# Will this change to a Trainium2 kernel pass its check?

The kernel runs 3 model parts in a row (ast, sdxl, stablelm) on the 8 cores of one Trainium2 chip. It is written with Tile and Bass and kept as a source tree under src/, which a build step joins into one file. The check builds it, runs it in the instruction-level simulator with the race detector on, and compares the outputs with a reference. The source before the change passes.

## The change

~~~diff
--- a/src/ast/attention.py
+++ b/src/ast/attention.py
@@ -18,7 +18,7 @@
     tally.wait(nc.vector, mark)
     bias, banks = p.wide_of("b_o", i), k.arena.banks[4:6]
     seeds = [seed(k, bank, n, (0, p.x[:, at : at + n], bias[:, at : at + n])) for (_, _, at, n), bank in zip(PIECES, banks)]
-    k.stream.window(10, k.exchange.left("mix_last"))
+    k.stream.window(19, k.exchange.left("mix_last"))
     filler()
     project(k, p, f"ast{i}_o", p.mix_in, PIECES, banks, seeds, HEADS.phases(p.got), meanwhile)
 
--- a/src/ast/config.py
+++ b/src/ast/config.py
@@ -4,6 +4,7 @@
 CHUNKS = 6
 OWN_BLOCKS = 12
 DOWN = 6
+UP = 3
 PIECES = (("", 0, 0, 384), ("", 384, 384, 384))
 NORM_BANKS = ((0, 2, False), (2, 3, True), (3, 5, False), (5, 6, True))
 EPS = 1e-5
--- a/src/ast/layer.py
+++ b/src/ast/layer.py
@@ -28,7 +28,7 @@
         else:
             qkv(k, p, i, x, lambda: (memory.turn(k, sdxl), k.warm(2, k.arena.banks[2])))
         v_bias = lambda u, i=i: p.cols.by_layer("b_v", i, u)[:HEAD]
-        attend(k, p, HEADS, window=31, v_bias=v_bias)
+        attend(k, p, HEADS, windows=(22, 0), v_bias=v_bias)
         if i == 0:
             more_loads()
             out(k, p, i, lambda: k.warm(4, k.arena.banks[3]), lambda: k.warm(2, k.arena.banks[3]))
--- a/src/ast/mlp.py
+++ b/src/ast/mlp.py
@@ -1,4 +1,4 @@
-from src.ast.config import CHUNKS, DOWN, EPS, NORM_BANKS, OWN_BLOCKS, PIECES
+from src.ast.config import CHUNKS, DOWN, EPS, NORM_BANKS, OWN_BLOCKS, PIECES, UP
 from src.common.dims import OWN, P
 from src.common.mlp import Mlp, Norm, hid_ready, hidden, seeds, share
 from src.common.residual import accumulate, settle
@@ -16,7 +16,8 @@
         bias=lambda name, m: cols.get(("b_up", i), m),
         wide=(f"b_down{i}", p.wide_of("b_down", i)),
         norm=norm,
-        entry=lambda name, m: (f"ast{i}_up", m, m == OWN_BLOCKS - 1),
+        entry=lambda name, m, j: (f"ast{i}_up{j // UP}", j % UP, m),
+        done=lambda name, m: [f"ast{i}_up{n}" for n in range(CHUNKS // UP) if m == OWN_BLOCKS - 1],
         windows=dict(pair=(21, 29)[i]),
     )
     share(k, p, norm, p.x, filler)
--- a/src/ast/plan.py
+++ b/src/ast/plan.py
@@ -1,4 +1,4 @@
-from src.ast.config import CHUNKS, DOWN, HEADS, LAYERS, OWN_BLOCKS, WIDTH
+from src.ast.config import CHUNKS, DOWN, HEADS, LAYERS, OWN_BLOCKS, UP, WIDTH
 from src.common.heads import HeadRows, V_COLS
 from src.common.arena import KEPT, KEPT_PLAN, SHARED, SHARED_PLAN
 from src.common.consts import Columns
@@ -50,8 +50,8 @@
         of = lambda key: k.ins[f"ast_w_{key}"][i]
         out.append(Entry(f"ast{i}_kq", CHUNKS, Grouped(of("k"), GROUP), Grouped(of("q"), GROUP)))
         out.append(Entry(f"ast{i}_v", CHUNKS, Grouped(of("v"), GROUP)))
-        out.append(Entry(f"ast{i}_up", CHUNKS, rows(of("up"), 0, CHUNKS)))
         out.append(Entry(f"ast{i}_o", CHUNKS, HeadRows(of("o"), HEADS)))
+        out += [Entry(f"ast{i}_up{n}", UP, rows(of("up"), UP * n, UP)) for n in range(CHUNKS // UP)]
         out += [Entry(f"ast{i}_down{n}", DOWN, rows(of("down"), DOWN * n, DOWN)) for n in range(OWN_BLOCKS // DOWN)]
     return out
 class Plan:
@@ -87,5 +87,5 @@
         first = [Side("x", lambda: k.side("x", self.x_in[:], k.ins["ast_x"][:, :]), 1536)]
         w = weights(k)
         wide = [Side(f"ast_wide{i}{key}", lambda i=i, key=key: self.load_wide(k, i, (key,)), 1536) for i in range(LAYERS) for key in WIDE_KEYS]
-        return first + w[0:4] + wide[0:2] + w[4:8] + memory + w[8:10] + wide[2:4] + w[10:]
+        return first + w[0:3] + wide[0:2] + w[3:9] + memory + w[9:10] + wide[2:4] + w[10:]
 
--- a/src/common/attend.py
+++ b/src/common/attend.py
@@ -1,18 +1,18 @@
 from src.common.dims import ACTF, ALU, AXIS, BF16, DIE, HEAD, P, SCALE, UNIT
 from src.common.heads import by_chunk, mix_plan
 from src.common.tally import Slot
-def attend(k, p, heads, window, before=None, gelu=True, v_bias=None):
+def attend(k, p, heads, windows, before=None, gelu=True, v_bias=None):
     ex, nc = k.exchange, k.nc
     att = Attention(k, heads, p)
-    k.stream.ahead = 4
-    k.stream.window(window, ex.left("v"))
-    k.stream.ahead = 3
+    k.stream.window(windows[0], ex.left("v"))
     def after_unit(u):
         ex.drain("k0", "k", "v")
         for tally in (k.act, k.dve):
             tally.wait(nc.gpsimd, tally.at)
         last = u == heads.units - 1
         ex.send(heads.arrival(u), mix_plan(heads, u, p.mixT, p.mix_in), distances=range(DIE))
+        if u == 0:
+            k.stream.window(windows[1], (k.pe, k.pe.at + 8))
         if last:
             n = ex.sent("past").at // 8
             ex.send("past", lambda me, to: [(k.ident[:32, 0:1], k.token[:, n : n + 1])], distances=(DIE,))
--- a/src/common/mlp.py
+++ b/src/common/mlp.py
@@ -6,9 +6,9 @@
         self.eps, self.gain, self.shift, self.banks = eps, gain, shift, banks
         self.groups, self.lands_on, self.layer_norm = groups, lands_on, layer_norm
 class Mlp:
-    def __init__(self, layer, chunks, blocks, gated, bias, wide, norm, entry, windows):
+    def __init__(self, layer, chunks, blocks, gated, bias, wide, norm, entry, done, windows):
         self.layer, self.chunks, self.blocks, self.gated = layer, chunks, blocks, gated
-        self.bias, self.wide, self.groups, self.norm, self.entry, self.windows = bias, wide, norm.groups, norm, entry, windows
+        self.bias, self.wide, self.groups, self.norm, self.entry, self.done, self.windows = bias, wide, norm.groups, norm, entry, done, windows
         self.width = chunks * P
 def share(k, p, c, x, filler=None, buffer=None):
     nc, ex = k.nc, k.exchange
@@ -36,6 +36,9 @@
     tally, mark = p.x_mark
     tally.wait(k.nc.vector, mark)
     return [seed(k, bank, n, (0, p.x[:, at : at + n], c.wide[1][:, at : at + n])) for (_, _, at, n), bank in zip(pieces, banks)]
+def weights(k, c, name, m, j):
+    entry, chunk, block = c.entry(name, m, j)
+    return k.stream.use(entry)[:, chunk, block * P : (block + 1) * P]
 def hidden(k, p, c, between={}):
     nc, banks = k.nc, k.arena.banks
     unit, p.hid_marks = 0, {}
@@ -47,12 +50,10 @@
         tally.wait(nc.tensor, mark)
         for m, i in first:
             bank = banks[len(names) * m + i]
-            entry, block, _ = c.entry(names[i], m)
-            w = k.stream.use(entry)
             if n == 0:
                 bank.claim(nc.tensor)
             ins = nc.tensor.matmul(
-                bank.ap[:, :OWN], lhsT=w[:, j, block * P : (block + 1) * P], rhs=p.hT_all[:, 0, j, :], start=n == 0, stop=n == len(p.h_ready) - 1
+                bank.ap[:, :OWN], lhsT=weights(k, c, names[i], m, j), rhs=p.hT_all[:, 0, j, :], start=n == 0, stop=n == len(p.h_ready) - 1
             )
             if n == len(p.h_ready) - 1:
                 together[m, i] = k.pe.tick(ins)
@@ -72,8 +73,6 @@
             out = p.hid[:, m, cols]
             for i, name in enumerate(names):
                 bank = banks[(len(names) * unit + i) % 6]
-                entry, block, last = c.entry(name, m)
-                w = k.stream.use(entry)
                 if slots == (0,) and (m, i) in together:
                     mark = together[m, i]
                 else:
@@ -81,14 +80,15 @@
                     for j in range(c.chunks):
                         ins = nc.tensor.matmul(
                             bank.ap[:, : n * OWN].rearrange("p (r n) -> p r n", r=n),
-                            lhsT=w[:, j, block * P : (block + 1) * P],
+                            lhsT=weights(k, c, name, m, j),
                             rhs=p.hT_all[:, slots[0] : slots[-1] + 1, j, :],
                             start=j == 0,
                             stop=j == c.chunks - 1,
                         )
                     mark = k.pe.tick(ins)
-                if last and slots is c.groups[-1][0]:
-                    k.stream.release(entry, mark)
+                if slots is c.groups[-1][0]:
+                    for entry in c.done(name, m):
+                        k.stream.release(entry, mark)
                 bias, src = c.bias(name, m), bank.ap[:, : n * OWN]
                 if i == 0:
                     act = p.acts[unit % 2] if c.gated else None
--- a/src/sdxl/layer.py
+++ b/src/sdxl/layer.py
@@ -9,7 +9,7 @@
     p.x_mark = x_mark
     qkv(k, p, y0)
     gather()
-    attend(k, p, HEADS, window=39, before=lambda: memory.send(k, p), gelu=False)
+    attend(k, p, HEADS, windows=(13, 13), before=lambda: memory.send(k, p), gelu=False)
 def rest(k, p, y0, after_share, steps, meanwhile):
     p.load_wide(k, ("b_co", "b_down"))
     memory.clear_q2(k, p)
--- a/src/sdxl/mlp.py
+++ b/src/sdxl/mlp.py
@@ -24,7 +24,8 @@
         bias=lambda name, m: cols.get(f"b_{name}", m),
         wide=("sdxl_b_down", p.wide_of("b_down")),
         norm=norm,
-        entry=lambda name, m: (f"sdxl_{name}{m // 5}", m % 5, m % 5 == 4),
+        entry=lambda name, m, j: (f"sdxl_{name}{m // 5}", j, m % 5),
+        done=lambda name, m: [f"sdxl_{name}{m // 5}"] if m % 5 == 4 else [],
         windows={"die": 34, 25: 25},
     )
     tally, mark = p.got["past"]
--- a/src/sdxl/self_attention.py
+++ b/src/sdxl/self_attention.py
@@ -32,7 +32,7 @@
                 yield a - at, y0[:, a % WRAP : a % WRAP + z - a], bias[:, a:z]
     seeds = [seed(k, bank, cols, *sources(at, cols)) for (_, _, at, cols), bank in zip(PIECES, banks)]
     k.stream.ahead = 5
-    k.stream.window(52, k.exchange.left("mix_last"))
+    k.stream.window(65, k.exchange.left("mix_last"))
     ex.sent("y0").wait(nc.scalar, ex.sent("y0").at)
     project(k, p, "sdxl_o", p.mix_in, PIECES, banks, seeds, HEADS.phases(p.got))
 
~~~

## Review

The change reshapes weight entries, their release and the stream windows. Which lines of src/ define or call the stream, its windows, its ahead setting, use and release?

~~~text
$ grep -rnE 'stream|\.ahead' src
src/sdxl/self_attention.py:21:    k.stream.window(13, k.exchange.left("die_b"))
src/sdxl/self_attention.py:34:    k.stream.ahead = 5
src/sdxl/self_attention.py:35:    k.stream.window(52, k.exchange.left("mix_last"))
src/sdxl/mlp.py:32:    k.stream.ahead = 4
src/sdxl/mlp.py:37:    k.stream.ahead = 5
src/sdxl/mlp.py:38:    k.stream.window(17, (k.pe, k.pe.at))
src/sdxl/mlp.py:55:                w = k.stream.use(f"sdxl_down{m // 5}")
src/sdxl/mlp.py:74:        k.stream.release(f"sdxl_down{i}")
src/sdxl/plan.py:5:from src.common.stream import Entry, Grouped, Side, rows
src/sdxl/memory.py:40:    w = k.stream.use("sdxl_ck")
src/sdxl/memory.py:49:    k.stream.release("sdxl_ck", m)
src/sdxl/memory.py:56:    w = k.stream.use("sdxl_cv")
src/sdxl/memory.py:61:    k.stream.release("sdxl_cv", m)
src/sdxl/cross_attention.py:13:        w = k.stream.use(f"sdxl_cq{half}")
src/sdxl/cross_attention.py:23:        k.stream.release(f"sdxl_cq{half}", m)
src/sdxl/cross_attention.py:121:    k.stream.window(52)
src/schedule.py:30:        k.stream.add(stream_order(k, a, s, q))
src/schedule.py:31:        k.stream.window(9)
src/schedule.py:62:    print("loads outside the windows:", k.stream.late)
src/schedule.py:63:def stream_order(k, a, s, q):
src/common/core.py:4:from src.common.stream import Stream
src/common/core.py:18:        self.stream = Stream(self)
src/common/stream.py:28:        self.ahead = 3
src/common/stream.py:84:        if len(self.steps) >= self.ahead:
src/common/stream.py:85:            tally, mark = self.steps[-self.ahead]
src/common/mlp.py:51:            w = k.stream.use(entry)
src/common/mlp.py:64:            k.stream.window(c.windows[got], k.exchange.left(got))
src/common/mlp.py:71:                k.stream.window(c.windows[unit])
src/common/mlp.py:76:                w = k.stream.use(entry)
src/common/mlp.py:91:                    k.stream.release(entry, mark)
src/common/attend.py:7:    k.stream.ahead = 4
src/common/attend.py:8:    k.stream.window(window, ex.left("v"))
src/common/attend.py:9:    k.stream.ahead = 3
src/common/qkv.py:42:            k.stream.release(f"{s.layer}_v")
src/common/qkv.py:48:    k.stream.release(f"{s.layer}_kq")
src/common/qkv.py:62:        w = k.stream.use_chunk(f"{s.layer}_kq", c)
src/common/qkv.py:69:        w = k.stream.use_chunk(f"{s.layer}_v", c)
src/common/qkv.py:73:    w = k.stream.use(f"{s.layer}_kq")
src/common/qkv.py:97:    w = k.stream.use(f"{s.layer}_v")
src/common/residual.py:20:        w = k.stream.use(f"{layer}{entry}")
(51 lines in all)
~~~

The grep placed the stream class in src/common/stream.py, with windows opened in attend.py, mlp.py, self_attention.py, cross_attention.py and schedule.py. How does Stream place entries in memory, order loads against releases, and handle a use of an entry that is not yet loaded?

~~~text
$ cat -n src/common/stream.py | sed -n '1,80p'
1	from src.common.arena import RING
2	from src.common.dims import P
3	from src.common.tally import Tally
4	STEP = 3200
5	AHEAD = 5
6	class Entry:
7	    def __init__(self, name, chunks, *sources):
8	        self.name, self.chunks, self.sources, cols = name, chunks, [], 0
9	        for src in sources:
10	            self.sources.append((cols, src.shape[-1], src))
11	            cols += src.shape[-1]
12	        self.cols = cols
13	        self.bytes = 2 * chunks * cols
14	        self.offset = self.ap = None
15	        self.steps = []
16	        self.marks = []
17	        self.freed = None
18	class Side:
19	    def __init__(self, name, emit, size):
20	        self.name, self.emit, self.bytes = name, emit, size
21	class Stream:
22	    def __init__(self, k):
23	        self.k, self.nc, self.eng = k, k.nc, k.nc.sync
24	        self.sems = [Tally(k.tc, f"load{i}") for i in range(2 * AHEAD)]
25	        self.queue, self.resident, self.by_name, self.late = [], [], {}, []
26	        self.head = 0
27	        self.steps = []
28	        self.ahead = 3
29	    def add(self, items):
30	        self.queue += items
31	        for e in items:
32	            assert e.name not in self.by_name, e.name
33	            self.by_name[e.name] = e
34	    def use(self, name, eng=None):
35	        e = self.by_name[name]
36	        while e.ap is None:
37	            self.late.append(self.queue[0].name)
38	            assert self._next(), f"{name}: the ring is too small for this order"
39	        for tally, mark in e.marks:
40	            tally.wait(eng or self.nc.tensor, mark)
41	        return e.ap
42	    def use_chunk(self, name, c):
43	        e = self.by_name[name]
44	        end, tally, mark = next(s for s in e.steps if s[0] > c)
45	        tally.wait(self.nc.tensor, mark)
46	        return e.ap[:, c, :]
47	    def release(self, name, mark=None):
48	        self.by_name[name].freed = self.k.pe.at if mark is None else mark
49	    def window(self, kilobytes, *after):
50	        left = 1024 * kilobytes
51	        while self.queue and self.queue[0].bytes <= left:
52	            size = self.queue[0].bytes
53	            for tally, mark in after:
54	                tally.wait(self.eng, mark)
55	            if not self._next():
56	                return
57	            left -= size
58	    def _next(self):
59	        e = self.queue[0]
60	        if isinstance(e, Side):
61	            self.queue.pop(0)
62	            e.emit()
63	            return True
64	        at = self.head if self.head + e.bytes <= RING else 0
65	        over = [r for r in self.resident if r.offset < at + e.bytes and r.offset + r.bytes > at]
66	        if any(r.freed is None for r in over):
67	            return False
68	        self.queue.pop(0)
69	        for r in over:
70	            self.k.pe.wait(self.eng, r.freed)
71	        self.resident = [r for r in self.resident if r not in over] + [e]
72	        e.offset = at
73	        flat = self.k.arena.ring[:, at // 2 : at // 2 + e.bytes // 2]
74	        e.ap = flat.rearrange("p (c m) -> p c m", c=e.chunks)
75	        step = min([max(1, STEP // (2 * e.cols)), *(src.group for _, _, src in e.sources if isinstance(src, Grouped))])
76	        for c in range(0, e.chunks, step):
77	            part = slice(c, min(c + step, e.chunks))
78	            self._step([(e.ap[p, c, at : at + n], ap) for at, n, src in e.sources for p, c, ap in parts(src, part)])
79	            e.steps.append((part.stop, *self.steps[-1]))
80	        e.marks = self.steps[-AHEAD:]
~~~

Stream lines 36 to 38 load a missing entry at its use, and line 49 opens a window with waits on given marks. The diff gives a tally and a future mark to window, which passes them to wait. How do Tally and its wait work?

~~~text
$ grep -rnE . src/common/tally.py
1:class Tally:
2:    def __init__(self, tc, name):
3:        self.sem = tc.alloc_semaphore(name)
4:        self.at = 0
5:        self.seen = {}
6:    def tick(self, ins, by=1):
7:        ins.then_inc(self.sem, by)
8:        self.at += by
9:        return self.at
10:    def expect(self, by):
11:        self.at += by
12:        return self.at
13:    def wait(self, eng, mark):
14:        if mark > self.seen.get(eng.engine, 0):
15:            eng.wait_ge(self.sem, mark)
16:            self.seen[eng.engine] = mark
17:class Slot:
18:    def __init__(self, ap):
19:        self.ap = ap
20:        self.credits = []
21:    def claim(self, eng):
22:        for tally, mark in self.credits:
23:            tally.wait(eng, mark)
24:        self.credits = []
25:    def give(self, tally, mark=None):
26:        self.credits.append((tally, tally.at if mark is None else mark))
~~~

Tally.wait lines 13 to 16 of tally.py accept any mark and skip it when the engine has already seen one as large. The diff makes attend open its second window on a PE mark eight ticks in the future. How do row, block and chunk in attend.py follow the first unit, and how many PE ticks come after it?

~~~text
$ cat -n src/common/attend.py | sed -n '76,155p'
76	        for u in range(1, last):
77	            self.chunk(u, 0)
78	            scores()
79	            self.before_last(u - 1)
80	            self.chunk(u, 1)
81	            self.finish(u - 1)
82	            scores()
83	            self.chunk(u, 2)
84	            scores()
85	            self.chunk(u, 3)
86	            scores()
87	            self.chunk(u, 4)
88	            scores()
89	            self.values(u, 0)
90	            self.values(u, 1)
91	            self.row(u + 1)
92	            self.chunk(u, 5)
93	            self.values(u, 2)
94	            self.turn(u - 1)
95	            self.values(u, 3)
96	            scores()
97	        self.block(last, 0, 0)
98	        self.before_last(last - 1)
99	        self.block(last, 0, 1)
100	        self.finish(last - 1)
101	        self.block(last, 1, 0)
102	        self.block_values(last, 0, self.s_banks[0])
103	        self.block(last, 1, 1)
104	        self.turn(last - 1)
105	        self.block(last, 2, 0)
106	        self.block_values(last, 1, self.s_banks[1])
107	        self.block(last, 2, 1)
108	        self.block_turn((0, 1), self.turn_bank, False)
109	        self.block_values(last, 2, self.s_banks[2])
110	        self.block_turn((2,), self.s_banks[3], True)
111	        self.r_bank.credits += self.turn_bank.credits
112	    def query(self, u, tb):
113	        tally, mark = self.q_marks[u]
114	        tally.wait(self.k.nc.tensor, mark)
115	        return self.Q[:, u * UNIT + tb * P : u * UNIT + (tb + 1) * P]
116	    def half(self, tb, half):
117	        k, nc = self.k, self.k.nc
118	        bank = self.s_banks[(3 * half + tb) % 4]
119	        if half == 1:
120	            self.far_k[0][0].wait(nc.tensor, self.far_k[0][1])
121	        q = self.query(0, tb)
122	        bank.claim(nc.tensor)
123	        k.pe.wait(nc.vector, k.pe.tick(nc.tensor.matmul(bank.ap[:, :UNIT], lhsT=q, rhs=self.K[:, half, 0, :], start=True, stop=True)))
124	        k.dve.tick(nc.vector.tensor_reduce(self.nm2[:, 0, tb, half : half + 1], bank.ap[:, :UNIT], axis=AXIS.X, op=ALU.max, negate=True))
125	        bank.give(k.dve)
126	        if half == 1:
127	            k.dve.wait(nc.vector, k.dve.at)
128	            nm = self.nm2[:, 0, tb]
129	            self.maxima[0, tb] = k.dve.tick(nc.vector.tensor_tensor(self.nmb[:, 0, tb : tb + 1], nm[:, 0:1], nm[:, 1:2], op=ALU.min))
130	    def score(self, u, tb, half):
131	        k, nc = self.k, self.k.nc
132	        self.scored += half == 0
133	        first = 2 * (self.scored % 2)
134	        pair, q = self.s_banks[first : first + 2], self.query(u, tb)
135	        pair[half].claim(nc.tensor)
136	        if half == 1:
137	            self.far_k[1][0].wait(nc.tensor, self.far_k[1][1])
138	        ins = nc.tensor.matmul(pair[half].ap[:, :UNIT], lhsT=q, rhs=self.K[:, half, u, :], start=True, stop=True)
139	        if half == 0:
140	            return
141	        k.pe.wait(nc.vector, k.pe.tick(ins))
142	        if u >= 2:
143	            k.pe.wait(nc.vector, self.row_read[u - 2])
144	        src = k.arena.psum[:, first : first + 2, :UNIT]
145	        self.maxima[u, tb] = k.dve.tick(nc.vector.tensor_reduce(self.nmb[:, u % 2, tb : tb + 1], src, axis=AXIS.XY, op=ALU.max, negate=True))
146	        for bank in pair:
147	            bank.give(k.dve)
148	    def row(self, u, block=None):
149	        k, nc = self.k, self.k.nc
150	        blocks = range(3) if block is None else (block,)
151	        k.dve.wait(nc.tensor, self.maxima[u, blocks[-1]])
152	        self.r_bank.claim(nc.tensor)
153	        out = self.r_bank.ap[HEAD : HEAD + 1]
154	        for tb in blocks:
155	            ins = nc.tensor.matmul(out[:, tb * P : (tb + 1) * P], lhsT=self.nmb[:, u % 2, tb : tb + 1], rhs=k.ident[:], start=True, stop=True)
~~~

How do lines 156 to 235 of attend.py tick the PE tally?

~~~text
$ cat -n src/common/attend.py | sed -n '156,235p'
156	        self.row_read[u] = k.pe.tick(ins)
157	        k.pe.wait(nc.scalar, k.pe.at)
158	        a, z = blocks[0] * P, (blocks[-1] + 1) * P
159	        m = k.act.tick(nc.scalar.copy(self.Q[HEAD : HEAD + 1, u * UNIT + a : u * UNIT + z], out[:, a:z]))
160	        for tb in blocks:
161	            self.rows[u, tb] = m
162	        self.r_bank.give(k.act)
163	    def keys(self, u, c):
164	        half, c = divmod(c, 3)
165	        return self.K[:, half, u, c * P : (c + 1) * P]
166	    def exp_bank(self):
167	        self.exps += 1
168	        bank = self.t_banks[self.exps % 2]
169	        bank.claim(self.k.nc.tensor)
170	        return bank
171	    def exp(self, step, ins, bank, src, dst):
172	        k, nc, u = self.k, self.k.nc, step[0]
173	        k.pe.wait(nc.scalar, k.pe.tick(ins))
174	        self.PT[u % 2].claim(nc.scalar)
175	        self.t_marks[step] = k.act.tick(nc.scalar.activation(dst, src, ACTF.Exp, scale=SCALE))
176	        bank.give(k.act)
177	    def chunk(self, u, c):
178	        k, nc = self.k, self.k.nc
179	        k.act.wait(nc.tensor, self.rows[u, 2])
180	        bank = self.exp_bank()
181	        ins = nc.tensor.matmul(bank.ap[:, :UNIT], lhsT=self.keys(u, c), rhs=self.Q[:, u * UNIT : (u + 1) * UNIT], start=True, stop=True)
182	        self.exp((u, c), ins, bank, bank.ap[:, :UNIT], self.PT[u % 2].ap[:, c, :])
183	    def block(self, u, tb, half):
184	        k, nc = self.k, self.k.nc
185	        k.act.wait(nc.tensor, self.rows[u, tb])
186	        bank, q = self.exp_bank(), self.query(u, tb)
187	        for c in range(3):
188	            ins = nc.tensor.matmul(bank.ap[:, c * P : (c + 1) * P], lhsT=self.keys(u, 3 * half + c), rhs=q, start=True, stop=True)
189	        src = bank.ap[:, :UNIT].rearrange("p (c n) -> p c n", c=3)
190	        self.exp((u, tb, half), ins, bank, src, self.PT[u % 2].ap[:, 3 * half : 3 * half + 3, tb * P : (tb + 1) * P])
191	    def wait_values(self, far):
192	        for tally, mark in self.v_marks:
193	            tally.wait(self.k.nc.tensor, mark)
194	        if far:
195	            self.far_v[0].wait(self.k.nc.tensor, self.far_v[1])
196	    def sum(self, u, tb, c, out, start, stop):
197	        lhsT, v = self.PT[u % 2].ap[:, c, tb * P : (tb + 1) * P], self.V[:, c // 3, u, c % 3, : HEAD + 1]
198	        return self.k.nc.tensor.matmul(out, lhsT=lhsT, rhs=v, start=start, stop=stop, skip_group_check=True)
199	    def values(self, u, c):
200	        k, n = self.k, HEAD + 1
201	        if c == 0:
202	            self.a_bank.claim(k.nc.tensor)
203	        k.act.wait(k.nc.tensor, self.t_marks[u, c])
204	        for tb in range(3):
205	            ins = self.sum(u, tb, c, self.a_bank.ap[:, tb * n : (tb + 1) * n], (c, tb) == (0, 0), c == 5)
206	        if c == 5:
207	            self.summed(u, ins)
208	    def block_values(self, u, tb, bank):
209	        k, n = self.k, HEAD + 1
210	        col = tb * n if u == 0 else 0
211	        if u or tb == 0:
212	            bank.claim(k.nc.tensor)
213	        for half in range(2):
214	            self.wait_values(half == 1)
215	            k.act.wait(k.nc.tensor, self.t_marks[u, tb, half])
216	            for c in range(3 * half, 3 * half + 3):
217	                ins = self.sum(u, tb, c, bank.ap[:, col : col + n], c == 0, c == 5)
218	        if u == 0 and tb == 2:
219	            self.summed(u, ins)
220	        elif u:
221	            m = k.pe.tick(ins)
222	            if tb == 2:
223	                self.PT[u % 2].give(k.pe)
224	            self.divide(u, m, bank, slice(tb, tb + 1))
225	    def summed(self, u, ins):
226	        m = self.k.pe.tick(ins)
227	        self.PT[u % 2].give(self.k.pe)
228	        self.divide(u, m, self.a_bank, slice(0, 3))
229	    def before_last(self, u):
230	        if u:
231	            self.values(u, 4)
232	    def finish(self, u):
233	        if u:
234	            self.values(u, 5)
235	        else:
~~~

Stream lines 58 to 80 place entries in a ring, wait on the PE tally for the freed mark of overlapped entries, and stop when one is unreleased. The stream imports RING from arena.py. What is the ring's size, and does anything else lie in its bytes?

~~~text
$ cat -n src/common/arena.py | sed -n '1,80p'
1	from src.common.dims import BANK, BF16, F32, P
2	from src.common.tally import Slot
3	RING = 91 * 1024
4	KEPT = RING
5	KEPT_PLAN = dict(
6	    ident=(0, 256),
7	    cols=(256, 1024),
8	    wide=(1280, 9216),
9	    x=(10496, 5120),
10	    memT=(15616, 4096),
11	    b_down=(15616, 2560),
12	    xn=(20736, 2560),
13	    hT=(23296, 1920),
14	    mix_in=(25216, 1920),
15	    stats=(27136, 192),
16	    small=(27328, 64),
17	    nm2=(27392, 64),
18	    nmb=(27456, 64),
19	    recs=(27520, 64),
20	    onehot=(27584, 1024),
21	    nmc=(28608, 64),
22	    nmcT=(28672, 1152),
23	    kvc=(29824, 832),
24	    lm_tables=(30656, 512),
25	    lm_cos=(31168, 384),
26	    lm_sin=(31840, 384),
27	    lm_masks=(32512, 512),
28	    idle=(33024, 1024),
29	    lm_shift=(34048, 32),
30	    token=(34112, 64),
31	)
32	KEPT_BYTES = 34176
33	SHARED = KEPT + KEPT_BYTES
34	SHARED_PLAN = dict(
35	    Q=(0, 3840),
36	    K=(3840, 7680),
37	    V=(11520, 3968),
38	    PT0=(15488, 4608),
39	    PT1=(20096, 4608),
40	    mixT=(24704, 2304),
41	    mixn0=(27008, 384),
42	    mixn1=(27392, 384),
43	    ast_hT=(49920, 4608),
44	    sdxl_hTq=(54528, 7680),
45	    scratch=(30336, 2304),
46	    KTc=(33280, 2560),
47	    Vs=(27776, 2560),
48	    Vc=(35840, 3840),
49	    mem=(57600, 4096),
50	    q2=(7680, 3840),
51	    PTc=(39680, 3840),
52	    mix_tok=(27904, 2560),
53	    hT_all=(49920, 7680),
54	    sdxl_part=(21760, 7680),
55	    ast_hid=(39680, 4608),
56	    ast_part=(44288, 1536),
57	    ast_sums=(62208, 1536),
58	    sums_in=(39680, 10240),
59	    hid=(57600, 7680),
60	    act0=(65280, 768),
61	    act1=(66048, 768),
62	    lm_hT=(0, 3840),
63	    lm_xres=(3840, 2048),
64	    lm_K=(5888, 3072),
65	    lm_V=(8960, 2112),
66	    lm_K_far=(11520, 3072),
67	    lm_V_far=(14592, 2112),
68	    lm_Q=(16704, 3072),
69	    lm_wv=(29440, 10240),
70	    lm_cos0=(39680, 384),
71	    lm_cos1=(40064, 384),
72	    lm_sin0=(40448, 384),
73	    lm_sin1=(40832, 384),
74	    lm_PT0=(42752, 1344),
75	    lm_PT1=(44096, 1344),
76	    lm_mixT=(45440, 1536),
77	    lm_y=(46976, 2048),
78	    lm_mix_all=(49920, 6144),
79	    lm_vT=(60672, 1536),
80	    lm_mix=(62208, 2048),
~~~

RING is 93184 bytes at arena line 3 and KEPT starts at its end, so no arena plan line seen overlaps the ring; the attend.py lines 76 to 235 did not show after_unit. Where does attend.py call after_unit relative to PE ticks?

~~~text
$ cat -n src/common/attend.py | sed -n '229,300p'
229	    def before_last(self, u):
230	        if u:
231	            self.values(u, 4)
232	    def finish(self, u):
233	        if u:
234	            self.values(u, 5)
235	        else:
236	            self.block_values(0, 2, self.a_bank)
237	    def divide(self, u, mark, bank, blocks):
238	        k, nc, count = self.k, self.k.nc, blocks.stop - blocks.start
239	        k.pe.wait(nc.vector, mark)
240	        sums = bank.ap[:, : count * (HEAD + 1)].rearrange("t (b n) -> t b n", b=count)
241	        rec = self.recs[:, u % 2, blocks]
242	        k.dve.wait(nc.vector, k.dve.tick(nc.vector.reciprocal(rec, sums[:, :, HEAD])))
243	        mixn = self.mixn[u % 2]
244	        mixn.claim(nc.vector)
245	        wide = rec.unsqueeze(2).to_broadcast([P, count, HEAD])
246	        k.dve.tick(nc.vector.tensor_tensor(mixn.ap[:, blocks], sums[:, :, :HEAD], wide, op=ALU.mult))
247	        bank.give(k.dve)
248	        self.norm_marks[u] = k.dve.at
249	    def turn(self, u):
250	        k, nc = self.k, self.k.nc
251	        k.dve.wait(nc.tensor, self.norm_marks[u])
252	        self.turn_bank.claim(nc.tensor)
253	        out, mixn = self.turn_bank.ap.bitcast(BF16), self.mixn[u % 2]
254	        for tb in range(3):
255	            ins = nc.tensor.transpose(out[:, tb * P : (tb + 1) * P], mixn.ap[:, tb, :], k.ident[:])
256	        m = k.pe.tick(ins)
257	        mixn.give(k.pe)
258	        self.place(u, m, by_chunk(out[:, :UNIT]), slice(0, 3), self.turn_bank, u >= self.last - 2)
259	        self.after_unit(u)
260	    def block_turn(self, blocks, bank, done):
261	        k, nc, u = self.k, self.k.nc, self.last
262	        k.dve.wait(nc.tensor, self.norm_marks[u])
263	        bank.claim(nc.tensor)
264	        out, mixn = bank.ap.bitcast(BF16)[:HEAD], self.mixn[u % 2]
265	        for tb in blocks:
266	            ins = nc.tensor.transpose(out[:, tb * P : (tb + 1) * P], mixn.ap[:, tb, :], k.ident[:])
267	        m = k.pe.tick(ins)
268	        span = slice(blocks[0], blocks[-1] + 1)
269	        self.place(u, m, by_chunk(out[:, :UNIT])[:, :, span], span, bank, done)
270	        if done:
271	            mixn.give(k.pe)
272	            self.after_unit(u)
273	    def place(self, u, mark, src, chunks, bank, on_dve):
274	        k, nc = self.k, self.k.nc
275	        rows, at = self.h.mix_rows(u), self.h.mix_col(u)
276	        dst = self.mixT[rows, at : at + UNIT].rearrange("p (s c t) -> p s c t", s=DIE, c=3)[:, :, chunks]
277	        bias = self.v_bias(u) if self.v_bias else None
278	        eng, tally = (nc.vector, k.dve) if on_dve else (nc.scalar, k.act)
279	        k.pe.wait(eng, mark)
280	        if on_dve:
281	            tally.tick(nc.vector.tensor_copy(dst, src) if bias is None else nc.vector.tensor_scalar(dst, src, bias, None, ALU.add))
282	        else:
283	            tally.tick(nc.scalar.copy(dst, src) if bias is None else nc.scalar.activation(dst, src, ACTF.Identity, bias=bias))
284	        bank.give(tally)
~~~

The ring order holds the memory items both before and after the change. What are the sdxl entries and Sides?

~~~text
$ cat -n src/sdxl/plan.py | sed -n '1,80p'
1	from src.common.arena import KEPT, KEPT_PLAN, SHARED, SHARED_PLAN
2	from src.common.consts import Columns
3	from src.common.dims import BF16, DIE, F32, HEAD, OWN, P, UNIT
4	from src.common.heads import HeadRows
5	from src.common.stream import Entry, Grouped, Side, rows
6	from src.common.tally import Slot
7	from src.sdxl.config import CHUNKS, HEADS, MEM, MEM_CHUNKS, OWN_BLOCKS, OWN_KV, WIDTH
8	COLUMN_KEYS = ("g_a", "b_a", "g_c", "b_c", "g_m", "b_m", "b_gate", "b_up")
9	WIDE_KEYS = ("b_o", "b_co", "b_down")
10	def halves(k, key):
11	    w = k.ins[f"sdxl_w_{key}"]
12	    return [Entry(f"sdxl_{key}{i}", CHUNKS, rows(w, 0, CHUNKS, 640 * i, 640)) for i in range(2)]
13	def memory_weights(k):
14	    return [Entry(f"sdxl_{key}", MEM_CHUNKS, Grouped(k.ins[f"sdxl_w_{key}"], MEM_CHUNKS)) for key in ("ck", "cv")]
15	def weights(k):
16	    k_q_v = [rows(k.ins[f"sdxl_w_{key}"], 0, CHUNKS) for key in "kqv"]
17	    out = [Entry("sdxl_kq", CHUNKS, *k_q_v[:2]), Entry("sdxl_v", CHUNKS, k_q_v[2])]
18	    out += [Entry(f"sdxl_o{i}", CHUNKS, HeadRows(k.ins["sdxl_w_o"], HEADS, 640 * i, 640)) for i in range(2)]
19	    for key in ("cq", "co"):
20	        out += halves(k, key)
21	    for i in range(2):
22	        for key in ("gate", "up"):
23	            out.append(Entry(f"sdxl_{key}{i}", CHUNKS, rows(k.ins[f"sdxl_w_{key}"], 0, CHUNKS, 640 * i, 640)))
24	    out += [Entry(f"sdxl_down{i}", 5, rows(k.ins["sdxl_w_down"], 5 * i, 5)) for i in range(2)]
25	    return out
26	class Plan:
27	    def __init__(self, k, ast):
28	        a = k.arena
29	        self.got = ast.got
30	        self.cols = self.columns(k)
31	        self.x = a.kept("x", [OWN, WIDTH], F32, tag="sdxl_x")
32	        self.y1 = a.kept("x", [OWN, WIDTH], BF16, tag="sdxl_y1")
33	        self.wide = a.kept("wide", [OWN, len(WIDE_KEYS) - 1, WIDTH], BF16, tag="sdxl_wide")
34	        self.b_down = a.kept("b_down", [OWN, WIDTH], BF16)
35	        self.hTq, self.h_pair_read = a.shared("sdxl_hTq", [P, DIE, CHUNKS, OWN], BF16), None
36	        self.Q, self.K, self.V, self.PT, self.mixn, self.mix_in = ast.Q, ast.K, ast.V, ast.PT, ast.mixn, ast.mix_in
37	        self.maxima = ast.maxima
38	        self.mixT = a.shared("mixT", [P, 3 * UNIT], BF16, tag="sdxl_mixT")
39	        self.mem = a.shared("mem", [MEM, MEM_CHUNKS * P], BF16)
40	        self.memT = a.kept("memT", [P, MEM_CHUNKS, MEM], BF16)
41	        self.k_own = a.kept("kvc", [P, 2, MEM], BF16, tag="k_own")
42	        self.v_own = a.put("v_own", [MEM, OWN_KV], BF16, KEPT + KEPT_PLAN["kvc"][0] + 512)
43	        self.KTc = a.shared("KTc", [P, CHUNKS, MEM], BF16)
44	        self.Vs = a.shared("Vs", [MEM, WIDTH], BF16)
45	        self.Vc = a.shared("Vc", [MEM, 2 * CHUNKS, HEAD + 2], BF16)
46	        self.onehot = a.kept("onehot", [P, 4, P], BF16)
47	        self.q2 = a.shared("q2", [P, CHUNKS, 2, OWN], BF16)
48	        self.nmc = a.kept("nmc", [OWN, 2 * CHUNKS], BF16)
49	        self.nmcT = a.kept("nmcT", [P, 3, 2 * OWN], BF16)
50	        self.PTc = a.shared("PTc", [P, 2 * CHUNKS, OWN], BF16)
51	        self.mix_tok = a.shared("mix_tok", [OWN, 2 * CHUNKS, HEAD], BF16)
52	        self.rec = a.kept("stats", [OWN, 2 * CHUNKS], F32, tag="sdxl_rec")
53	        self.hT_all = a.shared("hT_all", [P, 4, CHUNKS, OWN], BF16)
54	        self.acts = [Slot(a.shared(f"act{i}", [P, UNIT], BF16)[:]) for i in range(2)]
55	        self.hid = a.shared("hid", [P, OWN_BLOCKS, 4 * OWN], BF16)
56	        self.part = a.shared("sdxl_part", [P, 3, WIDTH], BF16)
57	        self.sums_in = a.shared("sums_in", [OWN, 4, WIDTH], BF16)
58	    def wide_of(self, key):
59	        return self.b_down[:] if key == "b_down" else self.wide[:, WIDE_KEYS.index(key), :]
60	    def columns(self, k):
61	        parts = [(key, k.ins[f"sdxl_{key}"][:]) for key in COLUMN_KEYS]
62	        return Columns(k, "sdxl", KEPT + KEPT_PLAN["cols"][0] + 480, parts, SHARED + SHARED_PLAN["scratch"][0] + 512)
63	    def memory_items(self, k):
64	        return [
65	            Side("mem", lambda: k.side("mem", self.mem[:], k.ins["sdxl_mem"][:, :]), 4096),
66	            *memory_weights(k),
67	        ]
68	    def load_wide(self, k, keys):
69	        k.dve.wait(k.nc.sync, k.dve.at)
70	        for key in keys:
71	            k.side(f"sdxl_{key}", self.wide_of(key), k.ins[f"sdxl_{key}"][:].partition_broadcast(OWN))
~~~

Stream lines 60 to 63 emit a Side with no check. Sides in the queue are emitted only when a window or a late use reaches them. They call k.side, and core.py owns the stream. How do core.side and core.loaded count and wait for side loads, and on what semaphores?

~~~text
$ cat -n src/common/core.py | sed -n '1,75p'
1	from src.common.arena import Arena
2	from src.common.dims import BF16, P
3	from src.common.exchange import Exchange
4	from src.common.stream import Stream
5	from src.common.tally import Tally
6	class Core:
7	    def __init__(self, tc, ins, outs):
8	        self.tc, self.nc, self.ins, self.outs = tc, tc.nc, ins, outs
9	        self.pe = Tally(tc, "pe_done")
10	        self.act = Tally(tc, "act_done")
11	        self.dve = Tally(tc, "dve_done")
12	        self.pool = Tally(tc, "pool_done")
13	        self.loads = {}
14	        self.arena = Arena(tc.nc)
15	        self.ident = self.arena.kept("ident", [P, P], BF16)
16	        self.idle = self.arena.kept("idle", [P, 512], BF16)
17	        self.token = self.arena.kept("token", [32, 4], BF16)
18	        self.stream = Stream(self)
19	        self.exchange = Exchange(self)
20	    def start_warm(self):
21	        self.dve.tick(self.nc.vector.memset(self.idle[:], 0.0))
22	        self.idle_mark = self.dve.at
23	    def warm(self, n, bank, cols=512):
24	        nc = self.nc
25	        if not n:
26	            return
27	        self.dve.wait(nc.tensor, self.idle_mark)
28	        bank.claim(nc.tensor)
29	        for _ in range(n):
30	            nc.tensor.matmul(bank.ap[:, :cols], lhsT=self.idle[:, :P], rhs=self.idle[:, :cols], start=True, stop=True)
31	    def side(self, name, out, in_, queue=None):
32	        if name not in self.loads:
33	            self.loads[name] = Tally(self.tc, f"load_{name}")
34	        self.loads[name].tick((queue or self.nc.sync).dma_start(out=out, in_=in_), 16)
35	    def loaded(self, name, *engines):
36	        tally = self.loads[name]
37	        for eng in engines:
38	            tally.wait(eng, tally.at)
39	        return tally, tally.at
~~~

core.loaded at lines 35 to 39 indexes the load tally by name, so a Side not yet emitted would fail the build; ast plan line 90 gives the order. Where in ast/attention.py does out read the b_o rows relative to its windows?

~~~text
$ cat -n src/ast/attention.py | sed -n '1,40p'
1	from src.ast.config import CHUNKS, EPS, HEADS, NORM_BANKS, PIECES
2	from src.ast.plan import GROUP
3	from src.common.consts import zero_row
4	from src.common.mlp import Norm, share
5	from src.common.qkv import GROUPS, Split, kqv
6	from src.common.residual import project, seed
7	def qkv(k, p, i, x, filler, after_own=lambda: None):
8	    cols = p.cols
9	    g, b = (lambda c, key=key: p.early.get(key, i, c) for key in ("g_a", "b_a"))
10	    share(k, p, Norm(EPS, g, b, NORM_BANKS, GROUPS, grouped=GROUP), x, filler, buffer=p.hTq)
11	    p.ones = zero_row(k, p.Q) if i else 0
12	    k.warm(1, k.arena.banks[5])
13	    kqv(k, p, Split(f"ast{i}", HEADS, CHUNKS, bias=lambda b: cols.by_layer("b_kq", i, b), warm=1), after_own)
14	def out(k, p, i, filler, meanwhile=None):
15	    nc = k.nc
16	    k.loaded(f"b_o{i}", nc.vector)
17	    tally, mark = p.x_mark
18	    tally.wait(nc.vector, mark)
19	    bias, banks = p.wide_of("b_o", i), k.arena.banks[4:6]
20	    seeds = [seed(k, bank, n, (0, p.x[:, at : at + n], bias[:, at : at + n])) for (_, _, at, n), bank in zip(PIECES, banks)]
21	    k.stream.window(10, k.exchange.left("mix_last"))
22	    filler()
23	    project(k, p, f"ast{i}_o", p.mix_in, PIECES, banks, seeds, HEADS.phases(p.got), meanwhile)
~~~

ast/attention.py line 16 needs the b_o Side of layer i emitted before out, ahead of the window at line 21; no assertion guards that order. The first grep was cut at 40 of 51 lines. By plan.py line 90, b_o1 sits behind ast1_up and ast1_o before the change; after it, b_o1 sits behind ast1_o but ahead of both up halves of layer 1. Which lines call stream.window, and which set windows or use entries through residual.py?

~~~text
$ grep -rnE 'stream\.window\(|windows=|window=|stream\.ahead|use\(f.\{layer|OWN_HEADS|class HeadRows|_w_[a-z]+.*shape|self\.shape' src
src/sdxl/self_attention.py:21:    k.stream.window(13, k.exchange.left("die_b"))
src/sdxl/self_attention.py:34:    k.stream.ahead = 5
src/sdxl/self_attention.py:35:    k.stream.window(52, k.exchange.left("mix_last"))
src/sdxl/layer.py:12:    attend(k, p, HEADS, window=39, before=lambda: memory.send(k, p), gelu=False)
src/sdxl/mlp.py:28:        windows={"die": 34, 25: 25},
src/sdxl/mlp.py:32:    k.stream.ahead = 4
src/sdxl/mlp.py:37:    k.stream.ahead = 5
src/sdxl/mlp.py:38:    k.stream.window(17, (k.pe, k.pe.at))
src/sdxl/cross_attention.py:121:    k.stream.window(52)
src/schedule.py:31:        k.stream.window(9)
src/common/stream.py:94:        self.group, self.shape = group, (P, w.shape[0] // P, w.shape[-1])
src/common/mlp.py:64:            k.stream.window(c.windows[got], k.exchange.left(got))
src/common/mlp.py:71:                k.stream.window(c.windows[unit])
src/common/attend.py:7:    k.stream.ahead = 4
src/common/attend.py:8:    k.stream.window(window, ex.left("v"))
src/common/attend.py:9:    k.stream.ahead = 3
src/common/heads.py:23:class HeadRows:
src/common/heads.py:26:        self.shape, self.heads = (P, 2 * heads.units, cols), heads
src/common/residual.py:20:        w = k.stream.use(f"{layer}{entry}")
src/ast/layer.py:31:        attend(k, p, HEADS, window=31, v_bias=v_bias)
src/ast/mlp.py:20:        windows=dict(pair=(21, 29)[i]),
src/ast/mlp.py:64:    k.stream.window((11, 0)[i], (k.dve, k.dve.at), (k.act, k.act.at))
src/ast/plan.py:12:OWN_HEADS = HEADS.units * HEAD
src/ast/attention.py:21:    k.stream.window(10, k.exchange.left("mix_last"))
src/stablelm/layer.py:57:    k.stream.window(17, k.exchange.left("lm_h"))
~~~

ast/mlp.py line 64 holds the 11-kilobyte window, so ck and cv precede attend of layer 1. The hazards are unfilled Sides, ring overlap and the future PE mark. Where does residual.py use and release the o entries?

~~~text
$ cat -n src/common/residual.py | sed -n '1,50p'
1	from src.common.dims import ALU, F32, OWN, P
2	from src.common.norm import measure
3	def seed(k, bank, cols, *sources):
4	    nc = k.nc
5	    k.dve.wait(nc.tensor, k.idle_mark)
6	    bank.claim(nc.tensor)
7	    m = k.pe.tick(nc.tensor.matmul(bank.ap[:, :cols], lhsT=k.idle[:, :P], rhs=k.idle[:, :cols], start=True, stop=True))
8	    k.pe.wait(nc.vector, m)
9	    for at, x, bias in sources:
10	        k.dve.tick(nc.vector.tensor_tensor(bank.ap[:OWN, at : at + x.shape[-1]], x, bias, op=ALU.add))
11	    return k.dve.at
12	def accumulate(k, bank, cols, terms):
13	    for lhsT, rhs in terms:
14	        ins = k.nc.tensor.matmul(bank.ap[:OWN, :cols], lhsT=lhsT, rhs=rhs, start=False, stop=True, skip_group_check=True)
15	    return ins
16	def project(k, p, layer, lhs, pieces, banks, seeds, phases, meanwhile=None, ready={}):
17	    nc = k.nc
18	    def part(piece, bank, these):
19	        entry, col, _, cols = piece
20	        w = k.stream.use(f"{layer}{entry}")
21	        def terms():
22	            for c in these:
23	                if c in ready:
24	                    ready[c][0].wait(nc.tensor, ready[c][1])
25	                yield lhs[:, c, :], w[:, c, col : col + cols]
26	        return accumulate(k, bank, cols, terms())
27	    for n, (these, arrival) in enumerate(phases):
28	        last = n == len(phases) - 1
29	        if last and meanwhile:
30	            meanwhile()
31	        if arrival:
32	            arrival[0].wait(nc.tensor, arrival[1])
33	        if last:
34	            break
35	        for piece, bank, mark in zip(pieces, banks, seeds):
36	            k.dve.wait(nc.tensor, mark)
37	            part(piece, bank, these)
38	    for n, (piece, bank, mark) in enumerate(zip(pieces, banks, seeds)):
39	        entry, _, at, cols = piece
40	        k.dve.wait(nc.tensor, mark)
41	        m = k.pe.tick(part(piece, bank, these))
42	        if n + 1 == len(pieces) or pieces[n + 1][0] != entry:
43	            k.stream.release(f"{layer}{entry}", m)
44	        settle(k, p, p.x, bank, at, cols)
45	def settle(k, p, x, bank, at, cols, cuts=()):
46	    nc, m = k.nc, k.pe.at
47	    edges = [at] + [c for c in cuts if at < c < at + cols] + [at + cols]
48	    rounded = x.dtype != F32
49	    if not rounded:
50	        for a, z in zip(edges, edges[1:]):
~~~

sdxl/mlp.py lines 32 and 37 lower ahead to 4 and raise it to 5, outside the diff. The diff deletes both ahead lines of attend.py. Does the changed kernel pass the check?

## Verdict

1. The change splits ast up into two entries, moves o ahead of them and resizes windows. It deletes ahead = 4 and ahead = 3 in attend.py, so no new drop skips a step wait (stream.py 84 to 85).
2. Sides: the first attend window is 22528 bytes: o 9216, wide rows 1536 + 1536, up0 9216, sum 21504. This holds in both ast layers, as ast/mlp.py 64 takes ck and cv first. The b_o rows therefore precede attention.py 16.
3. Ring: the second up half of layer 1 would end at 88576 + 9216 = 97792, above 93184, and wraps to 0. It covers kq, v and o of layer 0, each already released. stream.py 66 to 70 refuses unreleased bytes and waits for the freed mark.
4. Indices: the entry, chunk and block of both new lambdas match the rows of their entries. done releases both up halves at the last block of the last group, with an in-order PE mark.
5. The sdxl window waits for pe.at + 8. After turn(0), further scores, chunks and values of units 1 to 4 tick PE more than eight times. No stream use appears in the attend.py lines read. The ast value 0 adds no wait.
6. The heaviest risk is that future wait: it stays open, likely harmless. The unchanged ahead drop in sdxl/mlp.py keeps its step order.

Forecast: passes.

## The check

~~~text
tile_stack_ast_sdxl_stablelm.py: 37 modules, 2658 lines
Relative error of output 0 in the simulator: 3.936e-03
Relative error of output 1 in the simulator: 4.770e-03
Relative error of output 2 in the simulator: 5.050e-03
1 passed
~~~

## What the pass rests on

The last result shows relative errors for three outputs and 1 passed. The second up half of layer 0 rests on the PE wait in stream.use, and it now loads in the later window of attention.py line 21. What does the check report when that wait is absent for ast0_up1 alone?

weights in src/common/mlp.py calls stream.use, whose lines 39 and 40 make the PE wait for the load steps of the entry. The change moves ast0_up1 from the attend window to the window in out, close before hidden reads it. The steps of ast0_up0 that its own wait covers were issued earlier, and ast0_down0 is likely read only later, so nothing else seems to order this load before the PE. Without the wait, the matmuls of hidden read ring bytes that a DMA on another queue wrote unordered, and the race detector should report it.

~~~diff
--- a/src/common/mlp.py
+++ b/src/common/mlp.py
@@ -38,7 +38,8 @@
     return [seed(k, bank, n, (0, p.x[:, at : at + n], c.wide[1][:, at : at + n])) for (_, _, at, n), bank in zip(pieces, banks)]
 def weights(k, c, name, m, j):
     entry, chunk, block = c.entry(name, m, j)
-    return k.stream.use(entry)[:, chunk, block * P : (block + 1) * P]
+    w = k.stream.by_name[entry].ap if entry == "ast0_up1" else k.stream.use(entry)
+    return w[:, chunk, block * P : (block + 1) * P]
 def hidden(k, p, c, between={}):
     nc, banks = k.nc, k.arena.banks
     unit, p.hid_marks = 0, {}
~~~

Data race: the race detector should raise RaceCondition between the sync-queue DMA that writes ast0_up1 into the ring and the PE matmul in hidden of src/common/mlp.py in layer 0.

~~~text
tile_stack_ast_sdxl_stablelm.py: 37 modules, 2659 lines
E   concourse.bass_interp.WorkerRaceCondition: Worker process crashed during simulation: 5 (exit code 1), 6 (exit code 1), 7 (exit code 1), 8 (exit code 1)
E   Worker 5 raised bass_rust.RaceCondition: Single-core race (core 4)
E   READ(timed_kernel/ring_94) without proper synchronization with prior op WRITE(timed_kernel/ring_94) that updates load0 to 48, but this READ only waited on load0 >= 32. The prior op is SDMA packets on HWDGE queue of SP (qSPDynamicHW) engines 0,1,2,3,4,5,6,7,8,9,10,11,12,13,14,15 (#33 on engine 0).
E   Prior Instruction I-3459 :  SP DMACopy wait:S[load7]>=16 out=[dt.bfloat16@timed_kernel/ring_94_set+12672:[[46592, 128], [1, 1536]]] in=[dt.bfloat16@ast_w_up_set+589824:[[1536, 128], [1, 1536]]] queue=qSPDynamicHW mode=Copy oob_is_err=True cce_op=AluOpType.bypass single_packet=False ant_dge_precooked=True  update:S[load0]+=16 layer=timed_kernel
E   Current Instruction I-3837 :  PE Matmult out=[dt.float32@psum_set:[[4096, 128], [1, 96]]] in=[dt.bfloat16@timed_kernel/ast_hT_106_set+288:[[2304, 128], [1, 96]], dt.bfloat16@timed_kernel/ring_94_set+12672:[[46592, 128], [1, 128]]] start_tensor_calc=False stop_tensor_calc=False tile_size=(128, 128) tile_position=(0, 0)  layer=timed_kernel
E   Prior WRITE AP: PhysicalAccessPattern(ap=[[46592, 128], [1, 1536]], offset=12672, dtype=dt.bfloat16, dynamic_ap_info=None, memref='timed_kernel/ring_94', memsetref='timed_kernel/ring_94_set', shape_register=None, bass_ap=None)
E   Current READ AP: PhysicalAccessPattern(ap=[[46592, 128], [1, 128]], offset=12672, dtype=dt.bfloat16, dynamic_ap_info=None, memref='timed_kernel/ring_94', memsetref='timed_kernel/ring_94_set', shape_register=None, bass_ap=None)
E   Shadow view of prior WRITE:477
E   Shadow view of current READ:564
E   Prior Instruction Traceback:
E     File "test_sim_stack_ast_sdxl_stablelm.py", line 1161, in test_tile_stack_ast_sdxl_stablelm
E       _rtest()
E     File "test_sim_stack_ast_sdxl_stablelm.py", line 867, in test_tile_stack_ast_sdxl_stablelm
E       _ret = tile_stack_ast_sdxl_stablelm_kernel(tc, ins, outs)
E     File "src/main.py:36, in tile_stack_ast_sdxl_stablelm_kernel
E       schedule__run(tc, ins, outs)
E     File "src/schedule.py:47, in schedule__run
E       ast_layer__run(k, a, warm, more_loads, stages, s)
E     File "src/ast/layer.py:34, in ast_layer__run
E       ast_attention__out(k, p, i, lambda: k.warm(4, k.arena.banks[3]), lambda: k.warm(2, k.arena.banks[3]))
E     File "src/ast/attention.py:21, in ast_attention__out
E       k.stream.window(19, k.exchange.left("mix_last"))
E     File "src/common/stream.py:55, in window
E       if not self._next():
E     File "src/common/stream.py:78, in _next
E       self._step([(e.ap[p, c, at : at + n], ap) for at, n, src in e.sources for p, c, ap in common_stream__parts(src, part)])
E     File "src/common/stream.py:89, in _step
E       tally.tick(self.eng.dma_start(out=out, in_=in_), 16)
E   Current Instruction Traceback:
E     File "test_sim_stack_ast_sdxl_stablelm.py", line 1161, in test_tile_stack_ast_sdxl_stablelm
E       _rtest()
E     File "test_sim_stack_ast_sdxl_stablelm.py", line 867, in test_tile_stack_ast_sdxl_stablelm
E       _ret = tile_stack_ast_sdxl_stablelm_kernel(tc, ins, outs)
E     File "src/main.py:36, in tile_stack_ast_sdxl_stablelm_kernel
E       schedule__run(tc, ins, outs)
E     File "src/schedule.py:47, in schedule__run
E       ast_layer__run(k, a, warm, more_loads, stages, s)
E     File "src/ast/layer.py:40, in ast_layer__run
E       ast_mlp__mlp(k, p, i, False, warm, clear_rest)
E     File "src/ast/mlp.py:26, in ast_mlp__mlp
...
E     File "src/common/mlp.py:56, in common_mlp__hidden
E       ins = nc.tensor.matmul(
E   caused by RuntimeError: in instruction I-3837: OpDebugInfo(OpDebugInfoData { op_name: None, tensorizer_id: None, filename: Some("tile_stack_ast_sdxl_stablelm.py"), lineno: Some(997), bass_funcname: Some("common_mlp__hidden"), kernel_name: Some("test_tile_stack_ast_sdxl_stablelm:timed_kernel"), 
E   (The other workers' errors are in this exception's `raised`, and on stderr.)
1 failed
~~~

## Why

In the version that passed, `weights` in `src/common/mlp.py` calls `stream.use`, whose lines 39 and 40 of `src/common/stream.py` make the PE wait for the entry's load marks. In the second run that call was bypassed for `ast0_up1` alone, which the window at `src/ast/attention.py` line 21 loads. The check then raised RaceCondition: a PE matmul of `hidden` read the ring having waited only for `load0` >= 32, whereas the SP-queue write of those bytes raises `load0` to 48. That run bears out this one wait; the runs do not isolate the order of the Sides, the ring releases, the other window sizes or the `pe.at + 8` wait. In these runs, `hidden` held where it took its ring weights through `stream.use`, and raced where it took `ast0_up1` without that wait.

Read before the verdict: src/common/stream.py:1-80, src/common/attend.py:76-155, src/common/attend.py:156-235, src/common/arena.py:1-80, src/common/attend.py:229-300, src/sdxl/plan.py:1-80, src/common/core.py:1-75, src/ast/attention.py:1-40, src/common/residual.py:1-50.
